# Will this change to a Trainium2 kernel pass its check?

The kernel runs 3 model parts in a row (tinystar, lstm, stablelm) on the 8 cores of one Trainium2 chip. It is written with Tile and Bass and kept as a source tree under src/, which a build step joins into one file. The check builds it, runs it in the instruction-level simulator with the race detector on, and compares the outputs with a reference. The source before the change passes.

## The change

~~~diff
--- a/src/duet.py
+++ b/src/duet.py
@@ -3,7 +3,6 @@
 from src.common.types import Act
 from src.common.warm import warm
 from src.lstm import cell, project, start, steps
-from src.lstm.config import EARLY
 from src.stablelm import attend, heads, load, output
 class Duet:
     def __init__(self, lanes, arena, c, ls, sl, keys, stream, exchange, ins, vectors):
@@ -22,7 +21,6 @@
     def drive(self, i, quarters, step=(0, 1)):
         return lambda s: cell.drive(s, self.arena, self.c, self.ls, i, quarters, step)
     def second_drive(self, s):
-        s.pe.wait(s.dve, s.dve.n)
         self.drive(0, range(4), (1,))(s)
     def columns(self, s):
         load.columns(s, self.arena, self.c, self.sl, 4)
@@ -31,13 +29,8 @@
             warm(s, self.arena, 5, self.c.ident[:], self.ls.w_back[:, 0, :], n)
             s.done(s.pe, self.c.ident)
         return piece
-    def by_step(self, n):
-        return lambda s: s.give(("inputs", n // 2, n % 2), s.dve, cell.by_step(s, s.dve, self.ls, n // 2, n % 2))
-    def own_inputs(self, i):
-        def piece(s):
-            s.sp.wait(s.dve, s.dve.n)
-            project.own_columns(s, self.c, self.ls, i, self.own)
-        return piece
+    def own_inputs(self, s):
+        project.own_columns(s, self.c, self.ls, s.dve)
     def product(self, i):
         return lambda s: project.product(s, self.arena, self.c, self.ls, i, 7)
     def turned_rows(self, i):
@@ -58,8 +51,6 @@
         return lambda s: self.decode.scores(s, g)
     def rows(self, *groups):
         return lambda s: self.decode.rows(s, *groups)
-    def exp(self, s):
-        self.c.table(s, Act.Exp)
     def weigh(self, g):
         return lambda s: self.decode.weigh(s, g)
     def spread(self, g):
@@ -67,34 +58,31 @@
     def pieces(self):
         low, high = (0, 1), (2, 3)
         return (
-            (self.second_drive, self.by_step(2), self.by_step(3), self.own_inputs(0), self.late(3), self.drive(1, low), self.turn(2)),
-            (self.drive(1, high), self.by_step(4), self.by_step(5), self.own_inputs(1), self.columns, self.late(3), self.drive(2, low)),
-            (self.product(0), self.drive(2, (2,)), self.first_rows, self.by_step(6), self.late(3), self.drive(2, (3,)),
+            (self.second_drive, self.late(3), self.drive(1, low), self.turn(2)),
+            (self.drive(1, high), self.own_inputs, self.columns, self.late(3), self.drive(2, low)),
+            (self.product(0), self.drive(2, (2,)), self.first_rows, self.late(3), self.drive(2, (3,)),
              self.turned_rows(0), self.turn(2), self.warm(4)),
-            (self.statistics, self.late(3), self.own_inputs(2), self.drive(3, range(4), (0,))),
-            (self.by_step(7), self.own_inputs(3), self.late(1), self.own_columns, self.qkv(0), self.drive(3, range(4), (1,)),
-             self.turn(2)),
+            (self.statistics, self.late(3), self.drive(3, range(4), (0,))),
+            (self.late(1), self.own_columns, self.qkv(0), self.drive(3, range(4), (1,)), self.turn(2)),
             (self.turn(2), self.late(4), self.qkv(1), self.turn(1), self.rotate, self.turn(1), self.warm(4)),
             (self.product(1), self.queries, self.decode.prepare, self.late(2), self.turn(4), self.scores(0), self.turned_rows(1),
              self.scores(1), self.rows(0)),
-            (self.late(4), self.product(2), self.rows(1), self.exp, self.scores(2), self.weigh(0), self.weigh(1),
+            (self.late(4), self.product(2), self.rows(1), self.scores(2), self.weigh(0), self.weigh(1),
              self.turned_rows(2), self.scores(3), self.rows(2, 3), self.spread(0), self.spread(1)),
         )
     def sends(self):
         ls, sl, gather = self.ls, self.sl, self.exchange.gather
-        inputs = lambda n: lambda: start.send_inputs(ls, self.exchange, n)
         rows = lambda i: lambda: self.outputs.rows(self.exchange, ls, i)
         tokens, store = lambda: self.outputs.tokens(self.exchange, ls), self.outputs
-        return ((inputs(4), inputs(5)), (tokens, inputs(6)), (lambda: gather(sl.x[:], ls.first[:]), inputs(7), store.store_tokens), (), (rows(0),), (),
+        return ((), (tokens,), (lambda: gather(sl.x[:], ls.first[:]), store.store_tokens), (), (rows(0),), (),
                 (rows(1), lambda: store.store_rows(0)), (rows(2),))
     def run(self, outputs):
         self.outputs = outputs
         lanes, arena, c, ls, sl = self.lanes, self.arena, self.c, self.ls, self.sl
-        for n in range(EARLY):
-            start.send_inputs(ls, self.exchange, n, hold=n == 1)
+        start.send_inputs(ls, self.exchange)
         with Section(lanes, "start_state") as s:
             start.start_state(s, arena, c, ls)
-            c.table(s, Act.Sigmoid)
+            c.table(s, Act.Exp)
             load.small(s, self.ins, sl, self.vectors)
             s.sp.wait(s.act, s.act.n)
             self.stream.pump(s, 2)
--- a/src/lstm/cell.py
+++ b/src/lstm/cell.py
@@ -1,4 +1,3 @@
-from src.common import moves
 from src.common.types import P, Act, Alu
 from src.lstm.config import CELL, FORGET, FT, IN, KT, OUT, SEQS
 def gate(arena, i, t, q, n=1):
@@ -8,25 +7,19 @@
     both = p.w_in[:, 0:2, :]
     s.dve.mark(s.lanes.nc.vector.tensor_tensor(both, both, p.w_in[:, FT:KT, :], Alu.add))
     s.hand(s.dve, p.w_in)
-def by_step(s, lane, p, i, t):
-    src = p.xt[2 * i + t]
-    view = src[:].rearrange("p r (f b) -> p f b r", f=FT)
-    n = moves.copy(s, lane, p.xs[i][:, t].rearrange("p f (b r) -> p f b r", r=8), view)
-    s.done(lane, p.xs[i], src)
-    return n
 def drive(s, arena, c, p, i, quarters, steps=(0, 1)):
     nc = s.lanes.nc
-    s.claim(s.pe, *(("inputs", i, t) for t in steps), ("gates", i % 2))
+    s.claim(s.pe, ("gates", i % 2))
     opens = lambda q, t: i > 0 and (q == IN if len(steps) == 2 else t == 0 and q in (IN, OUT))
     for q in quarters:
         for t in steps:
             out = gate(arena, i, t, q)
             for k in range(FT):
-                nc.tensor.matmul(out, lhsT=p.w_in[:, k, q * P:(q + 1) * P], rhs=p.xs[i][:, t, k, :], start=opens(q, t) and k == 0, stop=False,
+                nc.tensor.matmul(out, lhsT=p.w_in[:, k, q * P:(q + 1) * P], rhs=p.inputs(2 * i + t, k), start=opens(q, t) and k == 0, stop=False,
                                  skip_group_check=True)
             last = nc.tensor.matmul(out, lhsT=p.b_in[:, q * P:(q + 1) * P], rhs=c.ones[:, 0:SEQS], start=False, stop=False, skip_group_check=True)
     s.pe.mark(last)
-    s.done(s.pe, p.w_in, p.b_in, p.xs[i], c.ones, arena.pairs[i % 2])
+    s.done(s.pe, p.w_in, p.b_in, *(p.xt[min(2 * i + t, 1)] for t in steps), c.ones, arena.pairs[i % 2])
 def back(s, arena, p, i, t, state):
     nc, counts = s.lanes.nc, []
     for q in range(4):
@@ -43,22 +36,26 @@
     old, new = p.cell[t], p.cell[1 - t]
     flat = p.gate[:].rearrange("p q b -> p (q b)")
     s.act.wait(s.pe, most)
-    sig = s.act.mark(nc.scalar.activation(flat[:, 0:CELL * SEQS], gate(arena, i, t, IN, 2), Act.Sigmoid))
+    half = s.act.mark(nc.scalar.activation(flat[:, 0:CELL * SEQS], gate(arena, i, t, IN, 2), Act.Tanh, scale=0.5))
     tan = s.act.mark(nc.scalar.activation(p.gate[:, CELL, :], gate(arena, i, t, CELL), Act.Tanh))
-    s.dve.wait(s.act, sig)
-    s.dve.mark(nc.vector.tensor_tensor(p.prod[:, 1, :], p.gate[:, FORGET, :], old[:], Alu.mult))
+    s.dve.wait(s.act, half)
+    s.dve.mark(nc.vector.scalar_tensor_tensor(p.prod[:, 1, :], p.gate[:, FORGET, :], 1.0, old[:], Alu.add, Alu.mult))
     s.dve.wait(s.act, tan)
-    s.dve.mark(nc.vector.tensor_tensor(p.prod[:, 0, :], p.gate[:, IN, :], p.gate[:, CELL, :], Alu.mult))
+    s.dve.mark(nc.vector.scalar_tensor_tensor(p.prod[:, 0, :], p.gate[:, IN, :], 1.0, p.gate[:, CELL, :], Alu.add, Alu.mult))
     s.dve.wait_self()
-    n = s.dve.mark(nc.vector.tensor_tensor(new[:], p.prod[:, 0, :], p.prod[:, 1, :], Alu.add))
+    n = s.dve.mark(nc.vector.tensor_tensor(p.prod[:, 1, :], p.prod[:, 0, :], p.prod[:, 1, :], Alu.add))
     s.act.wait(s.pe, ready)
-    out = s.act.mark(nc.scalar.activation(p.gate[:, OUT, :], gate(arena, i, t, OUT), Act.Sigmoid))
+    out = s.act.mark(nc.scalar.activation(p.gate[:, OUT, :], gate(arena, i, t, OUT), Act.Tanh, scale=0.5))
     s.give(("gates", i % 2), s.act, out)
     s.done(s.act, arena.pairs[i % 2])
     s.act.wait(s.dve, n)
-    n = s.act.mark(nc.scalar.activation(p.prod[:, 0, :], new[:], Act.Tanh))
+    n = s.act.mark(nc.scalar.activation(p.prod[:, 0, :], p.prod[:, 1, :], Act.Tanh, scale=0.5))
+    s.dve.wait(s.act, out)
+    s.dve.mark(nc.vector.tensor_scalar(p.gate[:, OUT, :], p.gate[:, OUT, :], 0.5, 0.5, Alu.mult, Alu.add))
+    s.dve.mark(nc.vector.tensor_scalar(new[:], p.prod[:, 1, :], 0.5, None, Alu.mult))
     s.dve.wait(s.act, n)
-    s.hand(s.act, p.gate, p.prod, new)
+    s.dve.wait_self()
+    s.hand(s.act, p.gate, p.prod)
     s.dve.mark(nc.vector.tensor_tensor(p.send[t][:], p.gate[:, OUT, :], p.prod[:, 0, :], Alu.mult))
     s.hand(s.dve, p.send[t])
     s.hand(s.dve, p.gate, p.prod, *p.cell, skip=1)
--- a/src/lstm/config.py
+++ b/src/lstm/config.py
@@ -3,5 +3,5 @@
 FT = 6
 FIRST_I, PER = 32, 12
 IN, FORGET, CELL, OUT = range(4)
-EARLY = 4
+AHEAD = (1, STEPS - 1)
 
--- a/src/lstm/plan.py
+++ b/src/lstm/plan.py
@@ -1,14 +1,18 @@
 from src.common.types import BF16, F32, P
-from src.lstm.config import FT, HID, KT, PER, SEQS, STEPS
+from src.lstm.config import AHEAD, FT, HID, KT, PER, SEQS, STEPS
 class Plan:
+    def inputs(self, n, k):
+        src = self.xt[0] if n == 0 else self.xt[1]
+        return src[:].rearrange("p r (n f b) -> p n f r b", f=FT, b=PER)[:, max(n - 1, 0), k]
     def __init__(self, arena):
         early = arena.region("act", skip=3072)
-        self.xt = [early.take(f"ls_xt{n}", [P, 8, FT * PER], BF16) for n in range(STEPS)]
+        self.xt = [early.take(f"ls_xt{i}", [P, 8, n * FT * PER], BF16) for i, n in enumerate(AHEAD)]
         act = arena.region("act", skip=12 * 1024)
         self.state = [act.take(f"ls_state{i}", [P, 2, KT, SEQS], BF16) for i in range(4)]
+        h0t = act.at
         self.h0t = act.take("ls_h0t", [P, KT, SEQS], BF16)
-        self.xs = [act.take(f"ls_xs{i}", [P, 2, FT, SEQS], BF16) for i in range(4)]
-        self.xown = act.take("ls_xown", [P, STEPS, SEQS], BF16)
+        self.xown = arena.place("ls_xown", [P, STEPS, SEQS], BF16, h0t)
+        act = arena.region("act", skip=36 * 1024)
         self.send = [act.take(f"ls_send{i}", [P, SEQS], BF16) for i in range(2)]
         self.cell = [act.take(f"ls_cell{i}", [P, SEQS], F32) for i in range(2)]
         self.gate = act.take("ls_gate", [P, 4, SEQS], F32)
--- a/src/lstm/project.py
+++ b/src/lstm/project.py
@@ -1,10 +1,13 @@
 import concourse.bass as bass
 from src.common import moves
 from src.common.types import P, Alu
-from src.lstm.config import FT, KT, SEQS
-def own_columns(s, c, p, i, lane):
-    src = p.xs[i][:, :, bass.ds(c.pid % FT, 1), :].rearrange("p t f b -> p t (f b)")
-    s.load(lane, p.xown[:, 2 * i:2 * i + 2, :], src, p.xown, p.xs[i])
+from src.lstm.config import AHEAD, FT, KT, PER, SEQS
+def own_columns(s, c, p, lane):
+    for i, n in enumerate(AHEAD):
+        src = p.xt[i][:].rearrange("p r (n f b) -> p n f r b", f=FT, b=PER)[:, :, bass.ds(c.pid % FT, 1)]
+        out = p.xown[:, i:i + n, :].rearrange("p n (f r b) -> p n f r b", f=1, r=8)
+        lane.mark((s.lanes.nc.scalar.copy if lane is s.act else s.lanes.nc.vector.tensor_copy)(out, src))
+    s.done(lane, p.xown, *p.xt)
 def product(s, arena, c, p, i, bank):
     nc = s.lanes.nc
     ps = arena.bank(bank)[:, 0:2 * SEQS]
@@ -12,8 +15,11 @@
     for k in range(KT):
         last = nc.tensor.matmul(ps, lhsT=p.w_own[:, k, :], rhs=p.state[i][:, :, k, :], start=k == 0, stop=k == KT - 1)
     s.dve.wait(s.pe, s.pe.mark(last))
-    n = s.dve.mark(nc.vector.scalar_tensor_tensor(p.yt[:].rearrange("p t b -> p (t b)"), ps, p.b_own[:, 0:1],
-                                                  p.xown[:, 2 * i:2 * i + 2, :].rearrange("p t b -> p (t b)"), Alu.add, Alu.add))
+    by_core = lambda t: t.rearrange("p (r b) -> p r b", r=8)
+    for t in range(2):
+        out, x = p.yt[:, t, :].rearrange("p (b r) -> p r b", r=8), by_core(p.xown[:, 2 * i + t, :])
+        last = nc.vector.scalar_tensor_tensor(out, by_core(ps[:, t * SEQS:(t + 1) * SEQS]), p.b_own[:, 0:1], x, Alu.add, Alu.add)
+    n = s.dve.mark(last)
     s.give(bank, s.dve)
     s.give("yt", s.dve, n)
     s.done(s.pe, p.w_own, p.state[i], arena.pairs[bank // 2])
--- a/src/lstm/start.py
+++ b/src/lstm/start.py
@@ -1,7 +1,7 @@
 from src.common import moves
 from src.common.types import P
 from src.lstm import cell
-from src.lstm.config import FIRST_I, KT, PER, SEQS
+from src.lstm.config import AHEAD, FIRST_I, KT, PER, SEQS
 def turned(s, arena, c, p, ready):
     out = p.xsend[:].rearrange("p s f b -> p f s b")
     for h, (lane, first, n) in enumerate(((s.act, 0, 4), (s.dve, 4, 2))):
@@ -14,18 +14,23 @@
         s.done(lane, arena.pairs[3])
     s.done(s.dve, p.y0)
     s.done(s.pe, p.y0, c.ident, arena.pairs[3])
-def send_inputs(p, exchange, n, hold=False):
-    exchange.gather(p.xt[n][:], p.xsend[:, n].rearrange("p f b -> p (f b)"), hold=hold)
+def send_inputs(p, exchange):
+    first = 0
+    for xt, n in zip(p.xt, AHEAD):
+        exchange.gather(xt[:], p.xsend[:, first:first + n].rearrange("p n f b -> p (n f b)"))
+        first += n
 def start_state(s, arena, c, p):
     nc = s.lanes.nc
     ps = arena.bank16(4)
     n = moves.turn(s, c, ps, [p.h0[k // 4][:, k % 4 * P:(k % 4 + 1) * P] for k in range(KT)], slice(0, SEQS))
-    moves.copy_after(s, s.dve, p.h0t[:].rearrange("p k b -> p (k b)"), ps[:, 0:KT * SEQS], (s.pe, n))
+    by_core = lambda t: t.rearrange("p k (r b) -> p k r b", r=8)
+    natural = lambda t: t.rearrange("p (k b r) -> p k r b", r=8, b=PER)
+    moves.copy_after(s, s.dve, by_core(p.h0t[:]), natural(ps[:, 0:KT * SEQS]), (s.pe, n))
     s.hand(s.dve, p.h0t)
     ps = arena.bank16(5)
     nc.tensor.transpose(ps[:, 0:SEQS], p.c0[:], c.ident[0:SEQS, 0:SEQS])
     n = s.pe.mark(nc.tensor.transpose(ps[:, SEQS:SEQS + 1], p.b_row[:], c.ident[0:1, 0:1]))
-    moves.copy_after(s, s.act, p.cell[0][:], ps[:, 0:SEQS], (s.pe, n))
+    moves.copy_after(s, s.act, by_core(p.cell[0][:].unsqueeze(1)), natural(ps[:, 0:SEQS]), (s.pe, n))
     moves.copy(s, s.act, p.b_own[:], ps[:, SEQS:SEQS + 1])
     cell.fold(s, p)
     s.done(s.pe, *p.h0, p.c0, p.b_row, c.ident, arena.pairs[2])
--- a/src/lstm/steps.py
+++ b/src/lstm/steps.py
@@ -7,8 +7,6 @@
         if n == 0:
             state = p.h0t
             cell.back(s, arena, p, 0, 0, state)
-            ready, _ = (cell.by_step(s, s.dve, p, 0, k) for k in range(2))
-            s.pe.wait(s.dve, ready)
             cell.drive(s, arena, c, p, 0, (0, 1, 2), (0,))
             first = most = s.pe.n
             cell.drive(s, arena, c, p, 0, (3,), (0,))
--- a/src/schedule.py
+++ b/src/schedule.py
@@ -15,7 +15,7 @@
 from src.tinystar import layers as tinystar
 from src.tinystar import load as tinystar_load
 from src.tinystar.plan import Plan as TinystarPlan
-SENDS = 2 + 2 * 2 + STEPS + STEPS + 1 + 1 + STEPS // 2 + 2 + 2
+SENDS = 2 + 2 * 2 + 2 + STEPS + 1 + 1 + STEPS // 2 + 2 + 2
 DMAS = RING + 4
 def all_loads(ins, c, ts, ls, sl):
     first, second = tinystar_load.loads(ins, ts, 0), tinystar_load.loads(ins, ts, 1)
--- a/src/stablelm/plan.py
+++ b/src/stablelm/plan.py
@@ -28,11 +28,13 @@
         self.mv = early.take("sl_mv", [P, 2], F32)
         self.rstd = early.take("sl_rstd", [P, 1], F32)
         self.stat = early.take("sl_stat", [P, 8, GROUPS], F32)
-        early = arena.region("act", skip=3 * KB)
+        self.ht = arena.region("act", skip=26112).take("sl_ht", [P, KT, P], BF16)
+        early = arena.region("act", skip=26112 + 4 * KB)
         self.qkv = early.take("sl_qkv", [P, 3 * OWN], F32)
         self.rot = early.take("sl_rot", [P, 2, 8 * 2 * ROT], F32)
         self.qd = early.take("sl_qd", [P, OWN], BF16)
         self.qx = early.take("sl_qx", [P, 2, HEADS, BATCH], BF16)
+        assert early.at <= arena.region("act", skip=36 * KB).at
         late = arena.region("act", skip=8 * KB)
         self.y2all = [late.take(f"sl_y2all{i}", [P, 8, OWN], BF16) for i in range(2)]
         self.xn = arena.region("act", skip=43904).take("sl_xn", [P, HALF], BF16)
@@ -43,13 +45,12 @@
         self.px = [dead.take(f"sl_px{g}", [P, 2, 8, PER], BF16) for g in range(GROUPS)]
         self.conv = dead.take("sl_conv", [P, 2, P], F32)
         assert dead.at <= arena.region("const", skip=11 * KB).at
-        self.ht = arena.region("act", skip=26112).take("sl_ht", [P, KT, P], BF16)
         late = arena.region("act", skip=16 * KB)
         self.m1 = late.take("sl_m1", [P, HEADS, P], BF16)
         self.mix32 = late.take("sl_mix32", [P, OWN], F32)
         self.mixb = late.take("sl_mixb", [P, OWN], BF16)
         self.mixt = [late.take(f"sl_mixt{i}", [P, 2, P // 2], BF16) for i in range(2)]
         self.y2 = [late.take(f"sl_y2{i}", [P, OWN], BF16) for i in range(2)]
-        late = arena.region("act", skip=30 * KB)
+        late = arena.region("act", skip=3 * KB)
         self.mixall = [late.take(f"sl_mixall{i}", [P, 8, 2, P // 2], BF16) for i in range(2)]
 
~~~

## Review

The change moves LSTM inputs into two gathered tiles, drops the by_step copies, replaces sigmoid with scaled tanh and relocates several tiles in the act region. What does the unchanged src/duet.py order around the dropped waits, and which piece runs in which step?

~~~text
$ cat -n src/duet.py | sed -n '1,80p'
1	from src.common import norm
2	from src.common.order import Section
3	from src.common.types import Act
4	from src.common.warm import warm
5	from src.lstm import cell, project, start, steps
6	from src.lstm.config import EARLY
7	from src.stablelm import attend, heads, load, output
8	class Duet:
9	    def __init__(self, lanes, arena, c, ls, sl, keys, stream, exchange, ins, vectors):
10	        self.lanes, self.arena, self.c, self.ls, self.sl, self.stream, self.exchange = lanes, arena, c, ls, sl, stream, exchange
11	        self.keys, self.decode = keys, attend.Decode(lanes.nc, arena, c, sl)
12	        self.own, self.vectors, self.ins = lanes.dma(), vectors, ins
13	    def turn(self, n):
14	        return lambda s: self.keys.turn(s, n)
15	    def pump(self, n):
16	        return lambda s: self.stream.pump(s, n)
17	    def late(self, n):
18	        def piece(s):
19	            s.sp.wait(s.dve, s.dve.n)
20	            self.stream.pump(s, n)
21	        return piece
22	    def drive(self, i, quarters, step=(0, 1)):
23	        return lambda s: cell.drive(s, self.arena, self.c, self.ls, i, quarters, step)
24	    def second_drive(self, s):
25	        s.pe.wait(s.dve, s.dve.n)
26	        self.drive(0, range(4), (1,))(s)
27	    def columns(self, s):
28	        load.columns(s, self.arena, self.c, self.sl, 4)
29	    def warm(self, n):
30	        def piece(s):
31	            warm(s, self.arena, 5, self.c.ident[:], self.ls.w_back[:, 0, :], n)
32	            s.done(s.pe, self.c.ident)
33	        return piece
34	    def by_step(self, n):
35	        return lambda s: s.give(("inputs", n // 2, n % 2), s.dve, cell.by_step(s, s.dve, self.ls, n // 2, n % 2))
36	    def own_inputs(self, i):
37	        def piece(s):
38	            s.sp.wait(s.dve, s.dve.n)
39	            project.own_columns(s, self.c, self.ls, i, self.own)
40	        return piece
41	    def product(self, i):
42	        return lambda s: project.product(s, self.arena, self.c, self.ls, i, 7)
43	    def turned_rows(self, i):
44	        return lambda s: project.turned(s, self.arena, self.c, self.ls, i, 7)
45	    def first_rows(self, s):
46	        project.first_rows(s, self.arena, self.c, self.ls, 6)
47	    def statistics(self, s):
48	        heads.statistics(s, self.sl)
49	    def own_columns(self, s):
50	        load.own_input(s, self.c, self.sl, self.own)
51	    def qkv(self, part):
52	        return lambda s: heads.project(s, self.arena, self.c, self.sl, part)
53	    def rotate(self, s):
54	        heads.rotate(s, self.sl)
55	    def queries(self, s):
56	        heads.spread(s, self.arena, self.c, self.sl, self.decode)
57	    def scores(self, g):
58	        return lambda s: self.decode.scores(s, g)
59	    def rows(self, *groups):
60	        return lambda s: self.decode.rows(s, *groups)
61	    def exp(self, s):
62	        self.c.table(s, Act.Exp)
63	    def weigh(self, g):
64	        return lambda s: self.decode.weigh(s, g)
65	    def spread(self, g):
66	        return lambda s: self.decode.spread(s, g)
67	    def pieces(self):
68	        low, high = (0, 1), (2, 3)
69	        return (
70	            (self.second_drive, self.by_step(2), self.by_step(3), self.own_inputs(0), self.late(3), self.drive(1, low), self.turn(2)),
71	            (self.drive(1, high), self.by_step(4), self.by_step(5), self.own_inputs(1), self.columns, self.late(3), self.drive(2, low)),
72	            (self.product(0), self.drive(2, (2,)), self.first_rows, self.by_step(6), self.late(3), self.drive(2, (3,)),
73	             self.turned_rows(0), self.turn(2), self.warm(4)),
74	            (self.statistics, self.late(3), self.own_inputs(2), self.drive(3, range(4), (0,))),
75	            (self.by_step(7), self.own_inputs(3), self.late(1), self.own_columns, self.qkv(0), self.drive(3, range(4), (1,)),
76	             self.turn(2)),
77	            (self.turn(2), self.late(4), self.qkv(1), self.turn(1), self.rotate, self.turn(1), self.warm(4)),
78	            (self.product(1), self.queries, self.decode.prepare, self.late(2), self.turn(4), self.scores(0), self.turned_rows(1),
79	             self.scores(1), self.rows(0)),
80	            (self.late(4), self.product(2), self.rows(1), self.exp, self.scores(2), self.weigh(0), self.weigh(1),
~~~

src/duet.py lines 24 to 79 show the dropped pe wait in second_drive and the pieces of steps 0 to 6. What does the rest of src/duet.py do in run, and in which order relative to the gathers?

~~~text
$ cat -n src/duet.py | sed -n '80,146p'
80	            (self.late(4), self.product(2), self.rows(1), self.exp, self.scores(2), self.weigh(0), self.weigh(1),
81	             self.turned_rows(2), self.scores(3), self.rows(2, 3), self.spread(0), self.spread(1)),
82	        )
83	    def sends(self):
84	        ls, sl, gather = self.ls, self.sl, self.exchange.gather
85	        inputs = lambda n: lambda: start.send_inputs(ls, self.exchange, n)
86	        rows = lambda i: lambda: self.outputs.rows(self.exchange, ls, i)
87	        tokens, store = lambda: self.outputs.tokens(self.exchange, ls), self.outputs
88	        return ((inputs(4), inputs(5)), (tokens, inputs(6)), (lambda: gather(sl.x[:], ls.first[:]), inputs(7), store.store_tokens), (), (rows(0),), (),
89	                (rows(1), lambda: store.store_rows(0)), (rows(2),))
90	    def run(self, outputs):
91	        self.outputs = outputs
92	        lanes, arena, c, ls, sl = self.lanes, self.arena, self.c, self.ls, self.sl
93	        for n in range(EARLY):
94	            start.send_inputs(ls, self.exchange, n, hold=n == 1)
95	        with Section(lanes, "start_state") as s:
96	            start.start_state(s, arena, c, ls)
97	            c.table(s, Act.Sigmoid)
98	            load.small(s, self.ins, sl, self.vectors)
99	            s.sp.wait(s.act, s.act.n)
100	            self.stream.pump(s, 2)
101	            self.keys.turn(s, 4)
102	        for n, (pieces, sends) in enumerate(zip(self.pieces(), self.sends())):
103	            steps.run(lanes, arena, c, ls, n, self.exchange, pieces, sends)
104	            if n == 3:
105	                norm.power(lanes, c, sl, self.exchange.cc.last_trigger)
106	                with Section(lanes, "centre") as s:
107	                    heads.turned(s, arena, c, sl)
108	        self.mix()
109	        outputs.rows(self.exchange, ls, 3)
110	        for half in range(2):
111	            self.exchange.gather(sl.mixall[half][:].rearrange("p r u b -> p r (u b)"), sl.mixt[half][:].rearrange("p u b -> p (u b)"))
112	        for i in range(1, 4):
113	            outputs.store_rows(i)
114	        with Section(lanes, "warm") as s:
115	            warm(s, arena, 0, self.c.ident[:], sl.w[2][:, 0:2, :], 5)
116	            s.done(s.pe, sl.w[2], self.c.ident)
117	        for half in range(2):
118	            output.run(lanes, arena, sl, half)
119	            rows = slice(half * 64, half * 64 + 64)
120	            self.exchange.to_first(sl.y2all[half][rows], sl.y2[half][rows], lambda r: sl.y2all[half][rows, r, :])
121	        for half in range(2):
122	            outputs.store_last(sl.y2all[half], half)
123	    def mix(self):
124	        d = self.decode
125	        with Section(self.lanes, "mix") as s:
126	            self.stream.pump(s, len(self.stream.loads) - self.stream.sent)
127	            d.weigh(s, 2)
128	            d.weigh(s, 3)
129	            d.mix(s, 0)
130	            self.product(3)(s)
131	            d.new_weights(s, 0)
132	            d.mix(s, 1)
133	            self.turned_rows(3)(s)
134	            d.spread(s, 2)
135	            d.take(s, 0)
136	            d.take(s, 1)
137	            self.qkv(2)(s)
138	            d.finish(s, 0)
139	            d.spread(s, 3)
140	            d.mix(s, 2)
141	            d.mix(s, 3)
142	            d.new_weights(s, 1)
143	            d.take(s, 2)
144	            d.take(s, 3)
145	            d.finish(s, 1)
146	            s.sp.wait(s.dve, s.dve.n)
~~~

src/duet.py lines 18 to 20 show late, which waits sp on dve before pumping. How do the semaphores, Section, hand, done, claim and give in src/common/order.py work?

~~~text
$ cat -n src/common/order.py | sed -n '1,73p'
1	class Lane:
2	    def __init__(self, engine, sem):
3	        self.engine, self.sem, self.n, self.seen = engine, sem, 0, {}
4	    def mark(self, inst, by=1):
5	        inst.then_inc(self.sem, by)
6	        self.n += by
7	        return self.n
8	    def wait(self, other, n):
9	        if n > self.seen.get(other, 0):
10	            self.engine.wait_ge(other.sem, n)
11	            self.seen[other] = n
12	    def wait_self(self):
13	        self.wait(self, self.n)
14	class Lanes:
15	    def __init__(self, tc, dmas):
16	        nc = tc.nc
17	        self.tc, self.nc = tc, nc
18	        self.spare = [tc.alloc_semaphore(f"dma{i}") for i in range(dmas)]
19	        self.pe = Lane(nc.tensor, tc.alloc_semaphore("lane_pe"))
20	        self.act = Lane(nc.scalar, tc.alloc_semaphore("lane_act"))
21	        self.dve = Lane(nc.vector, tc.alloc_semaphore("lane_dve"))
22	        self.pool = Lane(nc.gpsimd, tc.alloc_semaphore("lane_pool"))
23	        self.sp = Lane(nc.sync, None)
24	        self.dmas = []
25	    def dma(self):
26	        lane = Lane(None, self.spare.pop(0))
27	        self.dmas.append(lane)
28	        return lane
29	class Section:
30	    def __init__(self, lanes, name):
31	        self.lanes, self.name, self.keys, self.credits, self.arrivals = lanes, name, {}, {}, {}
32	        self.ends, self.hands, self.banks = {}, [], {}
33	        self.pe, self.act, self.dve, self.pool, self.sp = lanes.pe, lanes.act, lanes.dve, lanes.pool, lanes.sp
34	    def _all(self):
35	        return [self.pe, self.act, self.dve, self.pool, self.sp, *self.lanes.dmas]
36	    def __enter__(self):
37	        for lane in self._all():
38	            lane.n, lane.seen = 0, {}
39	        self.guard = self.lanes.tc.tile_critical(name=self.name, done=self.keys)
40	        self.guard.__enter__()
41	        return self
42	    def done(self, lane, *tensors):
43	        self.banks.update({(lane, t.name): (lane.n, t) for t in tensors if t.name.startswith("banks")})
44	        self.ends.setdefault(lane, {}).update((t.name, t) for t in tensors if not t.name.startswith("banks"))
45	    def hand(self, lane, *tensors, skip=0):
46	        self.hands.append((lane, lane.n + skip, tensors))
47	    def early(self, lane, *tensors):
48	        lane.engine.clobber_nop([lane.engine.lower_ap(t[:]) for t in tensors])
49	    def give(self, what, lane, n=None):
50	        self.credits.setdefault(what, []).append((lane, lane.n if n is None else n))
51	    def claim(self, lane, *what):
52	        for one in what:
53	            for other, n in self.credits.pop(one, ()):
54	                lane.wait(other, n)
55	    def arrived(self, lane, tensor):
56	        for dma, n in self.arrivals.get(tensor.name, ()):
57	            lane.wait(dma, n)
58	    def load(self, lane, out, in_, *tensors, engine=None, run=None):
59	        cap = {"max_dma_last_dim": run} if run else {}
60	        n = lane.mark((engine or self.lanes.nc.sync).dma_start(out=out, in_=in_, **cap), 16)
61	        if tensors:
62	            self.done(lane, *tensors)
63	        return n
64	    def __exit__(self, *args):
65	        if args[0] is None:
66	            for (lane, _), (n, bank) in self.banks.items():
67	                self.keys.setdefault((lane.sem, n), []).append(bank[:])
68	            for lane, n, tensors in self.hands:
69	                self.keys.setdefault((lane.sem, min(n, lane.n)), []).extend(t[:] for t in tensors)
70	            for lane in self._all():
71	                if lane.n:
72	                    self.keys.setdefault((lane.sem, lane.n), []).extend(t[:] for t in self.ends.get(lane, {}).values())
73	        return self.guard.__exit__(*args)
~~~

The LSTM tiles are placed in src/lstm/plan.py. Which offsets do the old LSTM tiles take in the act region?

~~~text
$ cat -n src/lstm/plan.py | sed -n '1,31p'
1	from src.common.types import BF16, F32, P
2	from src.lstm.config import FT, HID, KT, PER, SEQS, STEPS
3	class Plan:
4	    def __init__(self, arena):
5	        early = arena.region("act", skip=3072)
6	        self.xt = [early.take(f"ls_xt{n}", [P, 8, FT * PER], BF16) for n in range(STEPS)]
7	        act = arena.region("act", skip=12 * 1024)
8	        self.state = [act.take(f"ls_state{i}", [P, 2, KT, SEQS], BF16) for i in range(4)]
9	        self.h0t = act.take("ls_h0t", [P, KT, SEQS], BF16)
10	        self.xs = [act.take(f"ls_xs{i}", [P, 2, FT, SEQS], BF16) for i in range(4)]
11	        self.xown = act.take("ls_xown", [P, STEPS, SEQS], BF16)
12	        self.send = [act.take(f"ls_send{i}", [P, SEQS], BF16) for i in range(2)]
13	        self.cell = [act.take(f"ls_cell{i}", [P, SEQS], F32) for i in range(2)]
14	        self.gate = act.take("ls_gate", [P, 4, SEQS], F32)
15	        self.prod = act.take("ls_prod", [P, 2, SEQS], F32)
16	        self.xsend = act.take("ls_xsend", [P, STEPS, FT, PER], BF16)
17	        self.yt = act.take("ls_yt", [P, 2, SEQS], BF16)
18	        self.y1 = [act.take(f"ls_y1{i}", [SEQS, 2, P], BF16) for i in range(4)]
19	        self.y0 = arena.region("act", skip=46080).take("y0", [P, FT * P], BF16)
20	        const = arena.region("const", skip=11 * 1024)
21	        self.w_own = const.take("ls_w_own", [P, KT, P], BF16)
22	        self.b_in = const.take("ls_b_in", [1, 4 * P], BF16)
23	        self.b_own = const.take("ls_b_own", [P, 1], F32)
24	        raw = arena.region("raw")
25	        self.w_in = raw.take("ls_w_in", [P, KT, 4 * P], BF16)
26	        self.w_back = raw.take("ls_w_back", [P, KT, 4 * P], BF16)
27	        self.h0 = [arena.region("ring", skip=(8 + 9 * i) * 1024).take(f"ls_h0{i}", [SEQS, HID // 2], BF16) for i in range(2)]
28	        late = arena.region("ring", skip=62 * 1024)
29	        self.c0 = late.take("ls_c0", [SEQS, P], BF16)
30	        self.b_row = late.take("ls_b_row", [1, P], BF16)
31	        self.first = late.take("ls_first", [P, P], BF16)
~~~

The StableLM tiles are placed in src/stablelm/plan.py and the change moves qkv, rot, qd, qx and mixall; ht keeps skip=26112, only its line moves. Which other tiles share the act region there?

~~~text
$ cat -n src/stablelm/plan.py | sed -n '1,54p'
1	from src.common.types import BF16, F32, P
2	from src.stablelm.config import BATCH, CHUNK, GROUPS, HALF, HEADS, KT, OWN, PER, ROT, RUN
3	KB = 1024
4	VALUES = (("ring", 45 * KB), ("ring", 18 * KB), ("ring", 27 * KB), ("ring", 36 * KB), ("raw", 0), ("ring", 0), ("keys", 0), ("keys", 8 * KB))
5	class Plan:
6	    def __init__(self, arena):
7	        const = arena.region("const", skip=14 * KB + 512)
8	        self.rows = const.take("sl_rows", [2 * KT, P], BF16)
9	        self.vec = const.take("sl_vec", [P, 2 * KT], F32)
10	        self.bias = const.take("sl_bias", [1, 3 * OWN], BF16)
11	        self.cs16 = const.take("sl_cs16", [P, 4, ROT], BF16)
12	        self.cs = const.take("sl_cs", [P, 4, ROT], F32)
13	        self.stack = const.take("sl_stack", [P, OWN // HEADS], BF16)
14	        self.place = const.take("sl_place", [P, PER], F32)
15	        self.quarter = const.take("sl_quarter", [P, GROUPS], F32)
16	        self.w = [arena.region("ring", skip=skip * KB).take(f"sl_w{n}", [P, KT, OWN], BF16) for n, skip in (("q", 0), ("k", 9), ("v", 54))]
17	        self.w_o = arena.region("ring", skip=9 * KB).take("sl_w_o", [P, KT, OWN], BF16)
18	        keys = arena.region("keys")
19	        self.keys = [keys.take(f"sl_k{i}", [P, CHUNK, P, 2], BF16) for i in range(BATCH // CHUNK)]
20	        keys = arena.region("keys", skip=P)
21	        self.raw = [keys.take(f"sl_raw{i}", [P, CHUNK, RUN], BF16) for i in range(BATCH // CHUNK)]
22	        places = [(name, skip + at) for name, skip in VALUES for at in (0, 4 * KB)]
23	        self.values = [arena.region(name, skip=skip).take(f"sl_v{i}", [P, CHUNK, RUN], BF16) for i, (name, skip) in enumerate(places)]
24	        early = arena.region("act")
25	        self.x = early.take("sl_x", [P, 8, P], BF16)
26	        self.xown = early.take("sl_xown", [P, OWN], BF16)
27	        self.st = early.take("sl_st", [P, 2, 6], F32)
28	        self.mv = early.take("sl_mv", [P, 2], F32)
29	        self.rstd = early.take("sl_rstd", [P, 1], F32)
30	        self.stat = early.take("sl_stat", [P, 8, GROUPS], F32)
31	        early = arena.region("act", skip=3 * KB)
32	        self.qkv = early.take("sl_qkv", [P, 3 * OWN], F32)
33	        self.rot = early.take("sl_rot", [P, 2, 8 * 2 * ROT], F32)
34	        self.qd = early.take("sl_qd", [P, OWN], BF16)
35	        self.qx = early.take("sl_qx", [P, 2, HEADS, BATCH], BF16)
36	        late = arena.region("act", skip=8 * KB)
37	        self.y2all = [late.take(f"sl_y2all{i}", [P, 8, OWN], BF16) for i in range(2)]
38	        self.xn = arena.region("act", skip=43904).take("sl_xn", [P, HALF], BF16)
39	        dead = arena.region("const", skip=2 * KB)
40	        self.scores = dead.take("sl_scores", [P, GROUPS, P], F32)
41	        self.back = dead.take("sl_back", [P, GROUPS, P], BF16)
42	        self.weights = dead.take("sl_weights", [P, GROUPS, P], BF16)
43	        self.px = [dead.take(f"sl_px{g}", [P, 2, 8, PER], BF16) for g in range(GROUPS)]
44	        self.conv = dead.take("sl_conv", [P, 2, P], F32)
45	        assert dead.at <= arena.region("const", skip=11 * KB).at
46	        self.ht = arena.region("act", skip=26112).take("sl_ht", [P, KT, P], BF16)
47	        late = arena.region("act", skip=16 * KB)
48	        self.m1 = late.take("sl_m1", [P, HEADS, P], BF16)
49	        self.mix32 = late.take("sl_mix32", [P, OWN], F32)
50	        self.mixb = late.take("sl_mixb", [P, OWN], BF16)
51	        self.mixt = [late.take(f"sl_mixt{i}", [P, 2, P // 2], BF16) for i in range(2)]
52	        self.y2 = [late.take(f"sl_y2{i}", [P, OWN], BF16) for i in range(2)]
53	        late = arena.region("act", skip=30 * KB)
54	        self.mixall = [late.take(f"sl_mixall{i}", [P, 8, 2, P // 2], BF16) for i in range(2)]
~~~

src/lstm/plan.py ends xs and xown at skip 36 KB. Which waits order the vector engine in src/lstm/cell.py before the change?

~~~text
$ cat -n src/lstm/cell.py | sed -n '1,64p'
1	from src.common import moves
2	from src.common.types import P, Act, Alu
3	from src.lstm.config import CELL, FORGET, FT, IN, KT, OUT, SEQS
4	def gate(arena, i, t, q, n=1):
5	    bank = t if q < OUT else 1 - t
6	    return arena.bank(2 * (i % 2) + bank)[:, q * SEQS:(q + n) * SEQS]
7	def fold(s, p):
8	    both = p.w_in[:, 0:2, :]
9	    s.dve.mark(s.lanes.nc.vector.tensor_tensor(both, both, p.w_in[:, FT:KT, :], Alu.add))
10	    s.hand(s.dve, p.w_in)
11	def by_step(s, lane, p, i, t):
12	    src = p.xt[2 * i + t]
13	    view = src[:].rearrange("p r (f b) -> p f b r", f=FT)
14	    n = moves.copy(s, lane, p.xs[i][:, t].rearrange("p f (b r) -> p f b r", r=8), view)
15	    s.done(lane, p.xs[i], src)
16	    return n
17	def drive(s, arena, c, p, i, quarters, steps=(0, 1)):
18	    nc = s.lanes.nc
19	    s.claim(s.pe, *(("inputs", i, t) for t in steps), ("gates", i % 2))
20	    opens = lambda q, t: i > 0 and (q == IN if len(steps) == 2 else t == 0 and q in (IN, OUT))
21	    for q in quarters:
22	        for t in steps:
23	            out = gate(arena, i, t, q)
24	            for k in range(FT):
25	                nc.tensor.matmul(out, lhsT=p.w_in[:, k, q * P:(q + 1) * P], rhs=p.xs[i][:, t, k, :], start=opens(q, t) and k == 0, stop=False,
26	                                 skip_group_check=True)
27	            last = nc.tensor.matmul(out, lhsT=p.b_in[:, q * P:(q + 1) * P], rhs=c.ones[:, 0:SEQS], start=False, stop=False, skip_group_check=True)
28	    s.pe.mark(last)
29	    s.done(s.pe, p.w_in, p.b_in, p.xs[i], c.ones, arena.pairs[i % 2])
30	def back(s, arena, p, i, t, state):
31	    nc, counts = s.lanes.nc, []
32	    for q in range(4):
33	        for k in range(KT):
34	            last = nc.tensor.matmul(gate(arena, i, t, q), lhsT=p.w_back[:, k, q * P:(q + 1) * P], rhs=state[:, k, :],
35	                                    start=i + t == 0 and q in (IN, OUT) and k == 0, stop=k == KT - 1, skip_group_check=True)
36	            if (q, k) in ((IN, 0), (CELL, KT - 1), (OUT, KT - 1)):
37	                counts.append(s.pe.mark(last))
38	    s.done(s.pe, p.w_back, arena.pairs[i % 2])
39	    s.give(p.w_back.name, s.pe)
40	    return counts
41	def advance(s, arena, p, i, t, most, ready):
42	    nc = s.lanes.nc
43	    old, new = p.cell[t], p.cell[1 - t]
44	    flat = p.gate[:].rearrange("p q b -> p (q b)")
45	    s.act.wait(s.pe, most)
46	    sig = s.act.mark(nc.scalar.activation(flat[:, 0:CELL * SEQS], gate(arena, i, t, IN, 2), Act.Sigmoid))
47	    tan = s.act.mark(nc.scalar.activation(p.gate[:, CELL, :], gate(arena, i, t, CELL), Act.Tanh))
48	    s.dve.wait(s.act, sig)
49	    s.dve.mark(nc.vector.tensor_tensor(p.prod[:, 1, :], p.gate[:, FORGET, :], old[:], Alu.mult))
50	    s.dve.wait(s.act, tan)
51	    s.dve.mark(nc.vector.tensor_tensor(p.prod[:, 0, :], p.gate[:, IN, :], p.gate[:, CELL, :], Alu.mult))
52	    s.dve.wait_self()
53	    n = s.dve.mark(nc.vector.tensor_tensor(new[:], p.prod[:, 0, :], p.prod[:, 1, :], Alu.add))
54	    s.act.wait(s.pe, ready)
55	    out = s.act.mark(nc.scalar.activation(p.gate[:, OUT, :], gate(arena, i, t, OUT), Act.Sigmoid))
56	    s.give(("gates", i % 2), s.act, out)
57	    s.done(s.act, arena.pairs[i % 2])
58	    s.act.wait(s.dve, n)
59	    n = s.act.mark(nc.scalar.activation(p.prod[:, 0, :], new[:], Act.Tanh))
60	    s.dve.wait(s.act, n)
61	    s.hand(s.act, p.gate, p.prod, new)
62	    s.dve.mark(nc.vector.tensor_tensor(p.send[t][:], p.gate[:, OUT, :], p.prod[:, 0, :], Alu.mult))
63	    s.hand(s.dve, p.send[t])
64	    s.hand(s.dve, p.gate, p.prod, *p.cell, skip=1)
~~~

src/common/order.py lines 8 to 13 show that a lane waits for another lane, or itself by wait_self, through one semaphore each. src/lstm/plan.py lines 8 to 11 show h0t directly behind the four states, where the change puts xown as well. How does src/lstm/steps.py order each step, its sends and the release of h0t?

~~~text
$ cat -n src/lstm/steps.py | sed -n '1,27p'
1	from src.common.order import Section
2	from src.lstm import cell
3	def run(lanes, arena, c, p, n, exchange, pieces, after):
4	    i, t = divmod(n, 2)
5	    with Section(lanes, f"step{n}") as s:
6	        s.early(s.pe, arena.pairs[i % 2])
7	        if n == 0:
8	            state = p.h0t
9	            cell.back(s, arena, p, 0, 0, state)
10	            ready, _ = (cell.by_step(s, s.dve, p, 0, k) for k in range(2))
11	            s.pe.wait(s.dve, ready)
12	            cell.drive(s, arena, c, p, 0, (0, 1, 2), (0,))
13	            first = most = s.pe.n
14	            cell.drive(s, arena, c, p, 0, (3,), (0,))
15	            ready = s.pe.n
16	            s.done(s.pe, state)
17	        else:
18	            state = p.state[(n - 1) // 2]
19	            first, most, ready = cell.back(s, arena, p, i, t, state[:, (n - 1) % 2])
20	            s.hand(s.pe, state)
21	        cell.advance(s, arena, p, i, t, most, ready)
22	        s.sp.wait(s.pe, first)
23	        for piece in pieces:
24	            piece(s)
25	    exchange.gather(p.state[i][:, t], p.send[t][:])
26	    for piece in after:
27	        piece()
~~~

src/common/order.py shows wait_self as a semaphore wait of an engine on its own count; the changed step writes prod on the vector engine and later reads it there. Do the pages in docs/ say whether one engine's read after its own write needs a wait?

~~~text
$ grep -rnE 'same.engine|own write|pipelin|in.order|in order|drain|race detector' docs
(library or docs, not printed)
~~~

The grep pointed to docs/trainium-docs/engines/02-vector-engine.md lines 313 to 354, which hold a note on a read after a write of the same engine (line 325). Hazards now open: the unwaited read of prod by the vector engine, xown over h0t, mixall over the inputs tiles, and the dropped gather hold. What does the note on line 325 say?

~~~text
$ cat -n docs/trainium-docs/engines/02-vector-engine.md | sed -n '310,380p'
(library or docs, not printed)
~~~

docs/trainium-docs/engines/02-vector-engine.md line 325 reports stale reads in some cases tried on trn2 with instruction ordering left in its default, relaxed mode, between two consecutive vector instructions without a semaphore; a semaphore, one vector instruction in between or forced strict ordering removed them, and Bass without Tile's ordering has to place the semaphore itself. In the changed step prod is read on the vector engine with no wait of its own between. Which places in src/ wait on their own engine?

~~~text
$ grep -rnE 'wait_self|wait\(s\.dve, s\.dve|dve\.wait\(s\.dve|act\.wait\(s\.act|pool\.wait\(s\.pool' src
src/duet.py:19:            s.sp.wait(s.dve, s.dve.n)
src/duet.py:25:        s.pe.wait(s.dve, s.dve.n)
src/duet.py:38:            s.sp.wait(s.dve, s.dve.n)
src/duet.py:146:            s.sp.wait(s.dve, s.dve.n)
src/tinystar/start.py:19:    s.dve.wait_self()
src/tinystar/ffn.py:27:            s.dve.wait_self()
src/tinystar/ffn.py:33:    s.pe.wait(s.dve, s.dve.n)
src/tinystar/ffn.py:36:    s.pe.wait(s.dve, s.dve.n)
src/tinystar/attend.py:103:        s.dve.wait_self()
src/common/norm.py:10:    s.dve.wait_self()
src/common/norm.py:12:    s.dve.wait_self()
src/common/order.py:12:    def wait_self(self):
src/common/consts.py:21:            s.pool.wait(s.pool, n)
src/lstm/cell.py:52:    s.dve.wait_self()
src/stablelm/attend.py:55:        s.dve.wait_self()
src/stablelm/attend.py:69:        s.dve.wait_self()
src/stablelm/attend.py:71:        s.dve.wait_self()
src/stablelm/attend.py:74:        s.dve.wait_self()
src/stablelm/attend.py:76:        s.dve.wait_self()
src/stablelm/attend.py:79:        s.act.wait(s.dve, s.dve.n)
src/stablelm/attend.py:115:        s.dve.wait_self()
src/stablelm/attend.py:131:        s.dve.wait_self()
src/stablelm/attend.py:133:        s.dve.wait_self()
src/stablelm/load.py:23:    s.dve.wait_self()
src/stablelm/heads.py:47:    s.dve.wait_self()
src/stablelm/heads.py:52:    s.dve.wait_self()
src/stablelm/heads.py:54:    s.dve.wait_self()
src/stablelm/heads.py:57:    s.dve.wait_self()
src/stablelm/keys.py:12:            s.dve.wait_self()
~~~

src/stablelm/heads.py lines 47 to 57 hold four own-engine waits in the wait_self grep. Does the vector engine there ever read its own earlier write with one instruction between and no wait on itself, as the changed prod read does?

~~~text
$ cat -n src/stablelm/heads.py | sed -n '1,62p'
1	from src.common import moves, norm
2	from src.common.types import P, Alu, Axis
3	from src.stablelm.config import BATCH, E, EPS, GROUPS, HEADS, KT, OWN, PER, ROT
4	def halves(p):
5	    x = p.x[:].rearrange("b r n -> b (r n)")
6	    return [x[:, h * 512:(h + 1) * 512] for h in range(2)]
7	def statistics(s, p):
8	    norm.stats(s, halves(p), p, EPS)
9	    s.hand(s.dve, p.x)
10	def turned(s, arena, c, p):
11	    ready = [norm.centre(s, p.xn[:, h * 512:(h + 1) * 512], x, p) for h, x in enumerate(halves(p))]
12	    s.done(s.dve, p.mv, p.rstd, p.xn, p.x)
13	    for h, lane in enumerate((s.dve, s.act)):
14	        n = norm.turn(s, c, 6 + h, arena.bank16(6 + h), [p.xn[:, k * P:(k + 1) * P] for k in range(4 * h, 4 * h + 4)], ready[h])
15	        lane.wait(s.pe, n)
16	        scaled(s, lane, arena, p, h)
17	    s.done(s.pe, p.xn, c.ident, arena.pairs[3])
18	def scaled(s, lane, arena, p, h):
19	    ps = arena.bank16(6 + h)
20	    for k in (*range(4 * h, 4 * h + 4), *range(8 + 4 * h, 12 + 4 * h)):
21	        i = k % 4
22	        norm.scale(s, lane, p.ht[:, k, :], ps[:, i * P:(i + 1) * P], p.vec[:, k:k + 1], p.vec[:, KT + k:KT + k + 1])
23	    s.give(6 + h, lane)
24	    s.give(("ht", h), lane)
25	    s.done(lane, p.ht, p.vec, arena.pairs[3])
26	def project(s, arena, c, p, n):
27	    nc = s.lanes.nc
28	    bank, cols = 6 + n % 2, slice(n * OWN, (n + 1) * OWN)
29	    s.claim(s.pe, bank)
30	    ps = arena.bank(bank)[:, 0:OWN]
31	    for h in range(2):
32	        s.claim(s.pe, ("ht", h))
33	        for k in (*range(4 * h, 4 * h + 4), *range(8 + 4 * h, 12 + 4 * h)):
34	            nc.tensor.matmul(ps, lhsT=p.ht[:, k, :], rhs=p.w[n][:, k, :], start=k == 0, stop=False)
35	    k = s.pe.mark(nc.tensor.matmul(ps, lhsT=c.ones[:, 0:P], rhs=p.bias[:, cols], start=False, stop=True))
36	    s.give(p.w[n].name, s.pe, k)
37	    lane = s.dve if n % 2 else s.act
38	    s.give(bank, lane, moves.copy_after(s, lane, p.qkv[:, cols], ps, (s.pe, k)))
39	    s.give("qkv", lane)
40	    s.hand(s.pe, p.ht)
41	    s.done(s.pe, p.w[n], p.bias, c.ones, arena.pairs[3])
42	    s.done(lane, p.qkv, arena.pairs[3])
43	def rotate(s, p):
44	    nc = s.lanes.nc
45	    x = p.qkv[:, 0:2 * OWN].rearrange("p (h t r) -> p h t r", h=2 * HEADS, r=ROT)[:, :, 0:2, :]
46	    a, b = (p.rot[:, i, :].rearrange("p (h t r) -> p h t r", t=2, r=ROT) for i in range(2))
47	    s.dve.wait_self()
48	    s.dve.mark(nc.vector.tensor_tensor(a, x, p.cs[:, 0:2, :].unsqueeze(1).to_broadcast([P, 2 * HEADS, 2, ROT]), Alu.mult))
49	    for t in range(2):
50	        one = p.cs[:, 2 + t:3 + t, :].to_broadcast([P, 2 * HEADS, ROT])
51	        s.dve.mark(nc.vector.tensor_tensor(b[:, :, t, :], x[:, :, 1 - t, :], one, Alu.mult))
52	    s.dve.wait_self()
53	    n = s.dve.mark(nc.vector.tensor_tensor(x, a, b, Alu.add))
54	    s.dve.wait_self()
55	    q, k = p.qkv[:, 0:OWN], p.qkv[:, OWN:2 * OWN]
56	    s.dve.mark(nc.vector.tensor_tensor(k, q, k, Alu.mult))
57	    s.dve.wait_self()
58	    s.dve.mark(nc.vector.tensor_reduce(p.stat[:, 7, :], k.rearrange("p (h e) -> p h e", e=E), axis=Axis.X, op=Alu.add))
59	    moves.copy_after(s, s.act, p.qd[:], q, (s.dve, n))
60	    s.done(s.dve, p.qkv, p.rot, p.cs, p.stat)
61	    s.done(s.act, p.qkv, p.qd)
62	def regroup(s, p, ps, values, out, picks, rows=slice(0, P)):
~~~

In rotate of src/stablelm/heads.py the vector engine waits for itself before each read of its fresh write (lines 52 to 58). Does the check report the unwaited read of prod in advance?

## Verdict

1. The change gathers the LSTM inputs into two tiles, orders sequences by core, and replaces sigmoid with tanh of half the argument in advance.
2. Before, src/lstm/cell.py lines 52 and 53 put wait_self ahead of the vector engine's read of its own products in prod, and the sum went straight into new. The scalar engine read new after waiting for n (line 58).
3. Now the sum goes into prod[:, 1], marked n. The vector engine then waits for out, which the scalar engine marks before it waits for n, so out proves nothing about n. After the tensor_scalar on gate OUT, another reads prod[:, 1] into new. The waits for the tanh and for itself come only behind that read.
4. The vector-engine page leaves the semaphore for such a read to the author of hand-written Bass; src/stablelm/heads.py lines 52 to 57 place such waits. The detector's report is likely, not certain: in the cases the page measured on trn2 under relaxed ordering, one vector instruction in between also removed the stale read.
5. xown over h0t: step 0 lists h0t as read by the tensor engine (steps.py line 16); xown is written in step 1, likely ordered by Tile.
6. mixall over xt: the last xt read is in step 4; mixall is gathered behind the step 7 state gather, which needs every peer's step 6 state.
7. Dropped hold: later state sends depend on gathered xt. Core-number indexing on the vector engine and the moved qkv limit stay open, weighed low.

Forecast: data race.

## The check

~~~text
tile_stack_tinystar_lstm_stablelm.py: 35 modules, 1679 lines
E   concourse.bass_interp.WorkerRaceCondition: Worker process crashed during simulation: 1 (exit code 1), 2 (exit code 1), 3 (exit code 1), 4 (exit code 1), 5 (exit code 1), 6 (exit code 1), 7 (exit code 1), 8 (exit code 1)
E   Worker 1 raised bass_rust.RaceCondition: Single-core race (core 0)
E   READ(timed_kernel/ls_prod_156) without proper synchronization with prior op WRITE(timed_kernel/ls_prod_156) which is DVE instruction #152, but this READ is only synchronized with DVE instructions through #151.
E   Prior Instruction I-2710 : DVE TensorTensor wait:S[lane_dve]>=151 out=[dt.float32@timed_kernel/ls_prod_156_set+96:[[192, 128], [1, 96]]] in=[dt.float32@timed_kernel/ls_prod_156_set:[[192, 128], [1, 96]], dt.float32@timed_kernel/ls_prod_156_set+96:[[192, 128], [1, 96]]] op=AluOpType.add  update:S[lane_dve]++1 layer=timed_kernel
E   Current Instruction I-2717 : DVE TensorScalarPtr out=[dt.float32@timed_kernel/ls_cell1_154_set:[[96, 128], [1, 96]]] in=[dt.float32@timed_kernel/ls_prod_156_set+96:[[192, 128], [1, 96]], 0.5] op0=AluOpType.mult reverse0=False op1=AluOpType.bypass reverse1=False apply_transpose=False is_tensor_scalar_addr=False is_scalar_tensor_tensor=False is_tensor_tensor_scan=False negate_second_output=False  update:S[lane_dve]++1 layer=timed_kernel
E   Prior WRITE AP: PhysicalAccessPattern(ap=[[192, 128], [1, 96]], offset=96, dtype=dt.float32, dynamic_ap_info=None, memref='timed_kernel/ls_prod_156', memsetref='timed_kernel/ls_prod_156_set', shape_register=None, bass_ap=None)
E   Current READ AP: PhysicalAccessPattern(ap=[[192, 128], [1, 96]], offset=96, dtype=dt.float32, dynamic_ap_info=None, memref='timed_kernel/ls_prod_156', memsetref='timed_kernel/ls_prod_156_set', shape_register=None, bass_ap=None)
E   Shadow view of prior WRITE:971
E   Shadow view of current READ:971
E   Prior Instruction Traceback:
E     File "test_sim_stack_tinystar_lstm_stablelm.py", line 1161, in test_tile_stack_tinystar_lstm_stablelm
E       _rtest()
E     File "test_sim_stack_tinystar_lstm_stablelm.py", line 867, in test_tile_stack_tinystar_lstm_stablelm
E       _ret = tile_stack_tinystar_lstm_stablelm_kernel(tc, ins, outs)
E     File "src/main.py:10, in tile_stack_tinystar_lstm_stablelm_kernel
E       schedule__run(tc, ins, outs)
E     File "src/schedule.py:51, in schedule__run
E       duet__Duet(lanes, arena, c, ls, sl, keys, stream, exchange, ins, vectors).run(outputs)
E     File "src/duet.py:91, in run
E       lstm_steps__run(lanes, arena, c, ls, n, self.exchange, pieces, sends)
E     File "src/lstm/steps.py:19, in lstm_steps__run
E       lstm_cell__advance(s, arena, p, i, t, most, ready)
E     File "src/lstm/cell.py:46, in lstm_cell__advance
E       n = s.dve.mark(nc.vector.tensor_tensor(p.prod[:, 1, :], p.prod[:, 0, :], p.prod[:, 1, :], common_types__Alu.add))
E   Current Instruction Traceback:
E     File "test_sim_stack_tinystar_lstm_stablelm.py", line 1161, in test_tile_stack_tinystar_lstm_stablelm
E       _rtest()
E     File "test_sim_stack_tinystar_lstm_stablelm.py", line 867, in test_tile_stack_tinystar_lstm_stablelm
E       _ret = tile_stack_tinystar_lstm_stablelm_kernel(tc, ins, outs)
E     File "src/main.py:10, in tile_stack_tinystar_lstm_stablelm_kernel
E       schedule__run(tc, ins, outs)
E     File "src/schedule.py:51, in schedule__run
E       duet__Duet(lanes, arena, c, ls, sl, keys, stream, exchange, ins, vectors).run(outputs)
E     File "src/duet.py:91, in run
E       lstm_steps__run(lanes, arena, c, ls, n, self.exchange, pieces, sends)
E     File "src/lstm/steps.py:19, in lstm_steps__run
E       lstm_cell__advance(s, arena, p, i, t, most, ready)
E     File "src/lstm/cell.py:55, in lstm_cell__advance
E       s.dve.mark(nc.vector.tensor_scalar(new[:], p.prod[:, 1, :], 0.5, None, common_types__Alu.mult))
E   caused by RuntimeError: in instruction I-2717: OpDebugInfo(OpDebugInfoData { op_name: None, tensorizer_id: None, filename: Some("tile_stack_tinystar_lstm_stablelm.py"), lineno: Some(355), bass_funcname: Some("lstm_cell__advance"), kernel_name: Some("test_tile_stack_tinystar_lstm_stablelm:timed_kernel"), 
E   (The other workers' errors are in this exception's `raised`, and on stderr.)
1 failed
~~~

## Finding the cause

The check did report the unwaited read: I-2717 reads prod at offset 96, which I-2710 wrote as vector instruction #152, ordered through #151. Which waits stand between lines 46 and 55 of src/lstm/cell.py as changed, and does another vector read there lack one?

~~~text
$ cat -n src/lstm/cell.py | sed -n '33,61p'
33	    return counts
34	def advance(s, arena, p, i, t, most, ready):
35	    nc = s.lanes.nc
36	    old, new = p.cell[t], p.cell[1 - t]
37	    flat = p.gate[:].rearrange("p q b -> p (q b)")
38	    s.act.wait(s.pe, most)
39	    half = s.act.mark(nc.scalar.activation(flat[:, 0:CELL * SEQS], gate(arena, i, t, IN, 2), Act.Tanh, scale=0.5))
40	    tan = s.act.mark(nc.scalar.activation(p.gate[:, CELL, :], gate(arena, i, t, CELL), Act.Tanh))
41	    s.dve.wait(s.act, half)
42	    s.dve.mark(nc.vector.scalar_tensor_tensor(p.prod[:, 1, :], p.gate[:, FORGET, :], 1.0, old[:], Alu.add, Alu.mult))
43	    s.dve.wait(s.act, tan)
44	    s.dve.mark(nc.vector.scalar_tensor_tensor(p.prod[:, 0, :], p.gate[:, IN, :], 1.0, p.gate[:, CELL, :], Alu.add, Alu.mult))
45	    s.dve.wait_self()
46	    n = s.dve.mark(nc.vector.tensor_tensor(p.prod[:, 1, :], p.prod[:, 0, :], p.prod[:, 1, :], Alu.add))
47	    s.act.wait(s.pe, ready)
48	    out = s.act.mark(nc.scalar.activation(p.gate[:, OUT, :], gate(arena, i, t, OUT), Act.Tanh, scale=0.5))
49	    s.give(("gates", i % 2), s.act, out)
50	    s.done(s.act, arena.pairs[i % 2])
51	    s.act.wait(s.dve, n)
52	    n = s.act.mark(nc.scalar.activation(p.prod[:, 0, :], p.prod[:, 1, :], Act.Tanh, scale=0.5))
53	    s.dve.wait(s.act, out)
54	    s.dve.mark(nc.vector.tensor_scalar(p.gate[:, OUT, :], p.gate[:, OUT, :], 0.5, 0.5, Alu.mult, Alu.add))
55	    s.dve.mark(nc.vector.tensor_scalar(new[:], p.prod[:, 1, :], 0.5, None, Alu.mult))
56	    s.dve.wait(s.act, n)
57	    s.dve.wait_self()
58	    s.hand(s.act, p.gate, p.prod)
59	    s.dve.mark(nc.vector.tensor_tensor(p.send[t][:], p.gate[:, OUT, :], p.prod[:, 0, :], Alu.mult))
60	    s.hand(s.dve, p.send[t])
61	    s.hand(s.dve, p.gate, p.prod, *p.cell, skip=1)
~~~

Lines 53 to 57 show that from the sum on line 46 to the read on line 55 the vector engine waits for out alone, and wait_self on line 57 comes later. Both other fresh reads, on lines 46 and 59, follow a wait_self. Does a wait of the engine on itself ahead of line 54 cure the race?

RaceCondition names ls_prod: TensorScalarPtr I-2717 (src/lstm/cell.py line 55) reads offset 96, prod[:, 1], which TensorTensor I-2710 (line 46) wrote as DVE instruction #152, while the read is ordered through #151 only. Line 45 waits for the two products, so it reaches #151 and not the later sum. Line 53 waits for out, which the scalar engine marks on line 48, before its own wait for the sum on line 51, so out carries no knowledge of #152. The waits on lines 56 and 57 come behind the read. The change set this off by storing the doubled cell state in prod[:, 1] and halving it into new on line 55; before, the sum went straight into new and the vector engine did not read it again in the same call of advance.

~~~diff
--- a/src/lstm/cell.py
+++ b/src/lstm/cell.py
@@ -51,6 +51,7 @@
     s.act.wait(s.dve, n)
     n = s.act.mark(nc.scalar.activation(p.prod[:, 0, :], p.prod[:, 1, :], Act.Tanh, scale=0.5))
     s.dve.wait(s.act, out)
+    s.dve.wait_self()
     s.dve.mark(nc.vector.tensor_scalar(p.gate[:, OUT, :], p.gate[:, OUT, :], 0.5, 0.5, Alu.mult, Alu.add))
     s.dve.mark(nc.vector.tensor_scalar(new[:], p.prod[:, 1, :], 0.5, None, Alu.mult))
     s.dve.wait(s.act, n)
~~~

The vector engine waits for its count at the sum before both tensor_scalar instructions, so the reported read of prod is ordered. The wait can be met, since the sum stands ahead of it on the same engine. The check likely passes; a further error in the moved tiles was not excluded.

~~~text
tile_stack_tinystar_lstm_stablelm.py: 35 modules, 1680 lines
Relative error of output 0 in the simulator: 4.581e-03
Relative error of output 1 in the simulator: 4.905e-03
Relative error of output 2 in the simulator: 5.984e-03
1 passed
~~~

## Why

In the function advance of src/lstm/cell.py, the changed kernel let the vector engine write the doubled cell state into prod[:, 1] (line 46) and read it back to form new (line 55). Between the two, that engine waited for out alone, which the scalar engine marks on line 48, ahead of its own wait for the sum on line 51. RaceCondition names ls_prod: the read was synchronized through DVE instruction #151, the write was #152. With s.dve.wait_self() added behind the wait for out, as the only edit, the check passed.

In advance, the vector engine's reads of its own fresh writes to prod stood behind a wait_self issued after those writes, both before the change and in the version that passed; the read that failed had no such wait after the sum.

Read before the verdict: src/duet.py:1-80, src/duet.py:80-146, src/common/order.py:1-73, src/lstm/plan.py:1-31, src/stablelm/plan.py:1-54, src/lstm/cell.py:1-64, src/lstm/steps.py:1-27, docs/trainium-docs/engines/02-vector-engine.md:310-380, src/stablelm/heads.py:1-62.
